# Will this change to a Trainium2 kernel pass its check?

The kernel runs 3 model parts in a row (qformer, siglip, santa) on the 8 cores of one Trainium2 chip. It is written with Tile and Bass and kept as a source tree under src/, which a build step joins into one file. The check builds it, runs it in the instruction-level simulator with the race detector on, and compares the outputs with a reference. The source before the change passes.

## The change

~~~diff
--- a/src/common/norm.py
+++ b/src/common/norm.py
@@ -46,12 +46,12 @@
         fill.pop(0)(s)
     pe.wait(a)
     a = pe.did(chain(nc, var, [(ones[:], sq[:, j, :]) for j in [*range(own), *range(twice)]]))
-    if fill:
-        fill.pop(0)(s)
     act.wait(a)
     a = act.did(nc.scalar.activation(rstd, var, ACT.Ln, scale=1.0 / (128 * n), bias=k.consts.eps(eps)))
     act.wait(a)
     a = act.did(nc.scalar.activation(rstd, rstd, ACT.Exp, scale=-0.5))
+    if fill:
+        fill.pop(0)(s)
     dve.wait(a, g)
     return out, dve.did(nc.vector.tensor_tensor(out, out, over(rstd, n), ALU.mult))
 
--- a/src/common/setup.py
+++ b/src/common/setup.py
@@ -17,6 +17,7 @@
         nc.vector.wait_ge(k.eye_sem, 16)
         s.dve.did(nc.vector.tensor_copy(c.ident[:], c.id32[:]))
         c.fill(k, s)
+        k.warm.fill(k, s)
         heads.zeros(k, s, p)
         s.pool.settle()
         s.pool.did(nc.gpsimd.memset(k.stack3.raw[:], 0.0))
--- /dev/null
+++ b/src/common/warm.py
@@ -0,0 +1,11 @@
+BANK = 7
+class Warm:
+    def __init__(self, put, dtype):
+        self.source = put("warm", [128, 512], dtype)
+    def fill(self, k, s):
+        s.pool.settle()
+        return s.pool.did(k.nc.gpsimd.memset(self.source[:], 1.0))
+def warm(k, n):
+    for _ in range(n):
+        k.nc.tensor.matmul(k.arena.bank(BANK), lhsT=k.consts.ones[:], rhs=k.warm.source[:], start=True, stop=True)
+
--- a/src/qformer/layer.py
+++ b/src/qformer/layer.py
@@ -3,32 +3,38 @@
 from src.common.lines import Section
 from src.common.matmul import blocks_of, fold
 from src.common.out_proj import project
+from src.common.warm import warm
 from src.qformer import cross_attention, heads, inputs, memory, residual, self_attention
 from src.qformer.plan import CROSS, MEMORY, SELF
 ALU = mybir.AluOpType
 BLOCKS = (128, 128, 128)
 def self_half(k, p):
     with Section(k, "q_self") as s:
+        warm(k, 8)
         marks = inputs.turn_x(k, s, p)
-        a = k.stack.turn(k, s, 7)
+        a = k.stack.turn(k, s, 6)
         for line in (s.act, s.dve, s.pool):
             line.wait(a)
         b = heads.mask_bias(k, s, p, "q_b_q", 0)
         s.act.wait(b)
         marks = self_attention.project(k, s, p, marks)
-        own = lambda s: inputs.turn_own(k, s, p, 7, a)
-        fill = [lambda s: memory.turn(k, s, p, own(s))]
+        fill = [lambda s: memory.turn(k, s, p, inputs.turn_own(k, s, p, 6, a))]
         self_attention.run(k, s, p, marks, fill)
     k.x.scatter("mix0", p.mix_got[0][:], p.mix_give[:])
-def out_half(k, p, n, w, names, before=None, fill=()):
-    with Section(k, f"q_out{n}") as s:
-        if before:
-            before(s)
-        ps, a = project(k, s, w, lambda c: p.mix_got[n][:, c, :], 8, 6, 0)
-        residual.close(k, s, p, ps, a, names, fill)
-    k.x.gather(f"x{n}", p.x_all[n][:], p.x_give[:].rearrange("p j t -> p (j t)"))
+def first_out(k, p):
+    with Section(k, "q_out0") as s:
+        keys = lambda b, *tiles: memory.keys(k, s, p, b, tiles)
+        keys(0, 0, 1)
+        ps, a = project(k, s, p.w_o, lambda c: p.mix_got[0][:, c, :], 8, 6, 0)
+        marks = []
+        def rest(s):
+            memory.keys_out(k, s, p, 0, marks[-1])
+            memory.keys_out(k, s, p, 1, keys(1, 0, 1, 2, 3))
+        fill = [lambda s: keys(0, 2), lambda s: marks.append(keys(0, 3)), rest]
+        residual.close(k, s, p, ps, a, ("q_g_a", "q_b_a", None), fill)
+    k.x.gather("x0", p.x_all[0][:], p.x_give[:].rearrange("p j t -> p (j t)"))
+    k.x.scatter("k", p.kT[:], p.k_give[:])
 def values(k, p):
-    k.x.scatter("k", p.kT[:], p.k_give[:])
     with Section(k, "q_values") as s:
         a = k.stack2.turn(k, s, 5)
         s.dve.wait(a)
@@ -48,15 +54,17 @@
         marks = down(k, s, p.w_down, p.hid, marks, 6, BLOCKS, p.y_give, (3, 4, 5))
         s.hand(p.y_give, *marks)
         k.stack3.turn(k, s, 6)
+        warm(k, 12)
     k.x.scatter("y", p.y_got[:], p.y_give[:])
-def first_out(k, p):
-    fill = [lambda s: memory.keys(k, s, p, 1, (0, 1)), lambda s: memory.keys(k, s, p, 1, (2, 3))]
-    out_half(k, p, 0, p.w_o, ("q_g_a", "q_b_a", None), lambda s: memory.keys(k, s, p, 0, range(4)), fill)
-    values(k, p)
 def second_out(k, p):
-    out_half(k, p, 1, p.w_co, ("q_g_c", "q_b_c", "q_b_down"))
+    with Section(k, "q_out1") as s:
+        warm(k, 8)
+        ps, a = project(k, s, p.w_co, lambda c: p.mix_got[1][:, c, :], 8, 6, 0)
+        fill = [lambda s: warm(k, 2), lambda s: warm(k, 3), lambda s: warm(k, 14)]
+        residual.close(k, s, p, ps, a, ("q_g_c", "q_b_c", "q_b_down"), fill)
+    k.x.gather("x1", p.x_all[1][:], p.x_give[:].rearrange("p j t -> p (j t)"))
 def close(k, s, p):
     ps = k.arena.bank(0)[:, 0:192]
     a = s.pe.did(fold(k.nc, k.consts.ident, ps, p.y_got))
-    return residual.close(k, s, p, ps.rearrange("p (j t) -> p j t", t=32), a, ("q_g_m", "q_b_m", None), end=True)
+    return residual.close(k, s, p, ps.rearrange("p (j t) -> p j t", t=32), a, ("q_g_m", "q_b_m", None), [lambda s: warm(k, 2), lambda s: warm(k, 3), lambda s: warm(k, 4)], end=True)
 
--- a/src/qformer/memory.py
+++ b/src/qformer/memory.py
@@ -4,24 +4,24 @@
 def starts(c):
     return c // 2 * 192 + c % 2 * 64
 def turn(k, s, p, free):
-    for bank, (lo, hi) in zip(MEMORY, ((0, 8), (8, 11))):
-        if lo:
-            s.pe.wait(free)
-        ps, ins = turn_blocks(k, [p.mem_nat[:, 128 * j : 128 * j + 128] for j in range(lo, hi)], bank, 128)
+    for lo, hi in ((0, 8), (8, 11)):
+        s.pe.wait(free)
+        ps, ins = turn_blocks(k, [p.mem_nat[:, 128 * j : 128 * j + 128] for j in range(lo, hi)], MEMORY[0], 128)
         a = s.pe.did(ins)
         s.act.wait(a)
-        s.act.did(k.nc.scalar.copy(p.memT[:, lo:hi, :], ps))
+        free = s.act.did(k.nc.scalar.copy(p.memT[:, lo:hi, :], ps))
 def keys(k, s, p, b, tiles):
     nc, ps = k.nc, k.arena.bank(MEMORY[b])
     for t in tiles:
         at, here = starts(4 * b + t), ps[:, 128 * t : 128 * t + 128]
         chain(nc, here, [(p.w_ck[:, j, at : at + 128], p.memT[:, j, :]) for j in range(11)], stop=False)
         ins = nc.tensor.matmul(here, lhsT=p.rows[:, at : 128 + at], rhs=k.consts.ones[0:1, :], start=False, stop=True)
-    if 3 in tiles:
-        a = s.pe.did(ins)
-        s.act.wait(a)
-        a = s.act.did(nc.scalar.copy(p.k_give[:, 4 * b : 4 * b + 4, :], ps.rearrange("p (s r) -> p s r", r=128)))
-        s.hand(MEMORY[b], a)
+    return s.pe.did(ins)
+def keys_out(k, s, p, b, ready):
+    s.act.wait(ready)
+    ps = k.arena.bank(MEMORY[b])
+    a = s.act.did(k.nc.scalar.copy(p.k_give[:, 4 * b : 4 * b + 4, :], ps.rearrange("p (s r) -> p s r", r=128)))
+    s.hand(MEMORY[b], a)
 def values(k, s, p):
     nc = k.nc
     for b, bank in enumerate(MEMORY):
--- a/src/qformer/plan.py
+++ b/src/qformer/plan.py
@@ -1,8 +1,8 @@
 from src.common.arena import BF, F32
 from src.common.attend import Rings
 SELF = Rings(rows=(0, 1), shifted=(2, 3), sums=(5,), outputs=(4,))
-CROSS = Rings(rows=(0, 1), shifted=(2, 3), sums=(5, 7), outputs=(4, 6))
-MEMORY = (6, 7)
+CROSS = Rings(rows=(0, 1), shifted=(2, 3), sums=(5,), outputs=(4, 6))
+MEMORY = (6, 5)
 class Plan:
     def __init__(self, m):
         p = m.early.put
--- a/src/santa/layer.py
+++ b/src/santa/layer.py
@@ -3,7 +3,7 @@
 def turn_keys(k, p):
     with Section(k, "t_keys") as s:
         s.pool.did(k.nc.gpsimd.memset(p.q_got[:, 8:16, :], 0.0))
-        keys.turn(k, s, p, (4, 5, 6, 7))
+        keys.turn(k, s, p, (3, 4, 5, 6))
 def attention_half(k, p):
     dma = k.v_row_sem
     with Section(k, "t_new") as s:
@@ -18,7 +18,7 @@
 def out_half(k, p):
     nc, ones, ident = k.nc, k.consts.ones, k.consts.ident
     with Section(k, "t_out") as s:
-        ps = k.arena.bank(7)[0:96, 0:256]
+        ps = k.arena.bank(0)[0:96, 0:256]
         nc.tensor.matmul(ps, lhsT=ones[0:1, 0:96], rhs=p.rows[:, 128:384], start=True, stop=False)
         res = p.res_got[:].rearrange("p c (b i) -> p (c b) i", i=2)
         for i in range(2):
--- a/src/schedule.py
+++ b/src/schedule.py
@@ -7,6 +7,7 @@
 from src.common.rows_out import natural, store
 from src.common.setup import more_vectors, setup
 from src.common.stream import Stream
+from src.common.warm import Warm
 from src.common.vectors import Columns, Stack
 from src.qformer import layer as qformer
 from src.qformer import load as qformer_load
@@ -43,7 +44,7 @@
         self.stack, self.stack2, self.stack3 = Stack(put, "stack", 21), Stack(put, "stack2", 40), Stack(put, "stack3", 100)
         columns = Columns(self.stack, self.stack2, self.stack3)
         self.col, self.wide = columns.col, columns.wide
-        self.stream = Stream(self)
+        self.stream, self.warm = Stream(self), Warm(put, BF)
         self.y0_all = self.nc.dram_tensor("y0_all", [256, 768], BF)
         self.y1_all = self.nc.dram_tensor("y1_all", [256, 1152], BF)
 def between(k, p, s):
@@ -75,6 +76,7 @@
         st.after(p.mix_got[0])
         qformer_load.cross(k, p, st, pid)
         qformer.first_out(k, p)
+        qformer.values(k, p)
         st.after(p.x_all[0])
         qformer_load.late(k, p, st)
         siglip_load.vectors(k, k.stack3)
--- a/src/siglip/attention.py
+++ b/src/siglip/attention.py
@@ -9,7 +9,7 @@
 def project(k, s, p):
     nc, pe = k.nc, s.pe
     marks = []
-    for i, bank in enumerate((4, 5, 6, 7)):
+    for i, bank in enumerate((4, 5, 6, 3)):
         ps = k.arena.bank(bank)[0:108, 0:256]
         a = pe.did(chain(nc, ps, [(p.w_qkv[:, j, i, :], blocks_of(p.x_all[0], 32, j)) for j in range(9)]))
         bias = k.col(f"s_pack{i}", parts=108)
--- a/src/siglip/layer.py
+++ b/src/siglip/layer.py
@@ -3,6 +3,7 @@
 from src.common.lines import Section
 from src.common.matmul import blocks_of, fold
 from src.common.out_proj import project
+from src.common.warm import warm
 from src.siglip import attention as heads
 from src.siglip import residual
 from src.siglip.config import FF_BLOCKS
@@ -13,6 +14,7 @@
 def attention(k, p):
     with Section(k, "s_attention") as s:
         heads.run(k, s, p)
+        warm(k, 10)
     k.x.scatter("s_mix", p.mix_got[:], p.mix_give[:])
 def out(k, p):
     with Section(k, "s_out") as s:
@@ -27,6 +29,7 @@
         marks = up(k, s, p.w_up, lambda j: blocks_of(p.x_all[1], 32, j), 9, FF_BLOCKS, lambda m: bias(k, m), p.hid, (0, 1, 2))
         marks = down(k, s, p.w_down, p.hid, marks, 9, FF_BLOCKS, p.y_give, (3, 4, 5, 6))
         s.hand(p.y_give, *marks)
+        warm(k, 12)
     k.x.scatter("s_y", p.y_got[:], p.y_give[:])
 def close(k, s, p):
     ps = k.arena.bank(0)[:, 0:288]
--- a/src/siglip/plan.py
+++ b/src/siglip/plan.py
@@ -1,6 +1,6 @@
 from src.common.arena import BF, F32
 from src.common.attend import Rings
-ATTEND = Rings(rows=(0, 1), shifted=(2, 3), sums=(5,), outputs=(6, 7))
+ATTEND = Rings(rows=(0, 1), shifted=(2, 3), sums=(5,), outputs=(6, 4))
 class Plan:
     def __init__(self, m):
         p = m.siglip.put
--- a/src/siglip/residual.py
+++ b/src/siglip/residual.py
@@ -1,5 +1,6 @@
 from concourse import mybir
 from src.common.norm import layer_norm, total
+from src.common.warm import warm
 ALU = mybir.AluOpType
 def enter(k, s, p, y0T, ready):
     nc, wide = k.nc, k.wide
@@ -11,7 +12,7 @@
         s.dve.did(nc.vector.tensor_tensor(p.xb[:, lo:hi, :], y0T[:, 0 : hi - lo, :], wide("s_b_o", 32, lo, hi), ALU.add))
 def middle(k, s, p, ps, ready):
     nc, wide = k.nc, k.wide
-    out, a = layer_norm(k, s, total(k, ps, p.xb, p.r), [ready], 9, 0, 32, 1e-6, lambda lo, hi: wide("s_g_m", 32, lo, hi), 1)
+    out, a = layer_norm(k, s, total(k, ps, p.xb, p.r), [ready], 9, 0, 32, 1e-6, lambda lo, hi: wide("s_g_m", 32, lo, hi), 1, [lambda s: warm(k, 2), lambda s: warm(k, 3), lambda s: warm(k, 14)])
     s.dve.wait(a)
     a = s.dve.did(nc.vector.tensor_tensor(p.x_give[:], out, wide("s_b_m", 32), ALU.add))
     s.hand(p.x_give, a)
~~~

## Review

The diff moves the calls of memory.keys in src/qformer/layer.py, puts the turn of k.stack on bank 6 instead of 7, adds warm matmuls, and moves MEMORY from banks (6, 7) to (6, 5). In which order do the old sections of this file use banks 5, 6 and 7, and where do the stack turns and the scatter of k stand?

~~~text
$ cat -n src/qformer/layer.py | sed -n '1,65p'
1	from concourse import mybir
2	from src.common.ffn import down, up
3	from src.common.lines import Section
4	from src.common.matmul import blocks_of, fold
5	from src.common.out_proj import project
6	from src.qformer import cross_attention, heads, inputs, memory, residual, self_attention
7	from src.qformer.plan import CROSS, MEMORY, SELF
8	ALU = mybir.AluOpType
9	BLOCKS = (128, 128, 128)
10	def self_half(k, p):
11	    with Section(k, "q_self") as s:
12	        marks = inputs.turn_x(k, s, p)
13	        a = k.stack.turn(k, s, 7)
14	        for line in (s.act, s.dve, s.pool):
15	            line.wait(a)
16	        b = heads.mask_bias(k, s, p, "q_b_q", 0)
17	        s.act.wait(b)
18	        marks = self_attention.project(k, s, p, marks)
19	        own = lambda s: inputs.turn_own(k, s, p, 7, a)
20	        fill = [lambda s: memory.turn(k, s, p, own(s))]
21	        self_attention.run(k, s, p, marks, fill)
22	    k.x.scatter("mix0", p.mix_got[0][:], p.mix_give[:])
23	def out_half(k, p, n, w, names, before=None, fill=()):
24	    with Section(k, f"q_out{n}") as s:
25	        if before:
26	            before(s)
27	        ps, a = project(k, s, w, lambda c: p.mix_got[n][:, c, :], 8, 6, 0)
28	        residual.close(k, s, p, ps, a, names, fill)
29	    k.x.gather(f"x{n}", p.x_all[n][:], p.x_give[:].rearrange("p j t -> p (j t)"))
30	def values(k, p):
31	    k.x.scatter("k", p.kT[:], p.k_give[:])
32	    with Section(k, "q_values") as s:
33	        a = k.stack2.turn(k, s, 5)
34	        s.dve.wait(a)
35	        s.dve.did(k.nc.vector.tensor_tensor(p.xb[:], p.xb[:], k.wide("q_b_co", 32), ALU.add))
36	        s.pool.wait(a)
37	        heads.mask_bias(k, s, p, "q_b_cq", 1)
38	        memory.values(k, s, p)
39	    k.x.scatter("v", p.v[:], p.v_give[:])
40	def cross_half(k, p):
41	    with Section(k, "q_cross") as s:
42	        cross_attention.run(k, s, p)
43	    k.x.scatter("mix1", p.mix_got[1][:], p.mix_give[:])
44	def ffn(k, p, beside):
45	    with Section(k, "q_ffn") as s:
46	        beside(s)
47	        marks = up(k, s, p.w_up, lambda j: blocks_of(p.x_all[1], 32, j), 6, BLOCKS, lambda m: k.col("q_b_up", m), p.hid, (0, 1, 2))
48	        marks = down(k, s, p.w_down, p.hid, marks, 6, BLOCKS, p.y_give, (3, 4, 5))
49	        s.hand(p.y_give, *marks)
50	        k.stack3.turn(k, s, 6)
51	    k.x.scatter("y", p.y_got[:], p.y_give[:])
52	def first_out(k, p):
53	    fill = [lambda s: memory.keys(k, s, p, 1, (0, 1)), lambda s: memory.keys(k, s, p, 1, (2, 3))]
54	    out_half(k, p, 0, p.w_o, ("q_g_a", "q_b_a", None), lambda s: memory.keys(k, s, p, 0, range(4)), fill)
55	    values(k, p)
56	def second_out(k, p):
57	    out_half(k, p, 1, p.w_co, ("q_g_c", "q_b_c", "q_b_down"))
58	def close(k, s, p):
59	    ps = k.arena.bank(0)[:, 0:192]
60	    a = s.pe.did(fold(k.nc, k.consts.ident, ps, p.y_got))
61	    return residual.close(k, s, p, ps.rearrange("p (j t) -> p j t", t=32), a, ("q_g_m", "q_b_m", None), end=True)
~~~

The old file turns k.stack2 on bank 5 in q_values (line 33), and the diff now puts MEMORY[1] keys on bank 5 just before it, whose copy is recorded by s.hand. Which classes and functions define Section, hand, did, wait, settle and turn, and in which files do they lie?

~~~text
$ grep -rnE 'class |def (hand|did|wait|settle|turn|needs|take|bank|chain|fold|turn_blocks|layer_norm|project|close|scatter|gather|keys|values|mask_bias)\b|\.hand\(|\.take\(' src
src/schedule.py:24:class Memory:
src/schedule.py:33:class State:
src/common/turn.py:2:def turn_blocks(k, views, bank, rows):
src/common/norm.py:6:class Norm:
src/common/norm.py:16:def layer_norm(k, s, x, ready, own, twice, width, eps, gain, bank, fill=()):
src/common/arena.py:6:class Arena:
src/common/arena.py:28:    def bank(self, i, dtype=F32):
src/common/arena.py:31:class Region:
src/common/lines.py:2:class Line:
src/common/lines.py:5:    def did(self, ins):
src/common/lines.py:9:    def wait(self, *marks):
src/common/lines.py:12:    def settle(self):
src/common/lines.py:15:class Section:
src/common/lines.py:22:    def hand(self, tensor, *marks):
src/common/stream.py:2:class Stream:
src/common/consts.py:4:class Consts:
src/common/vectors.py:3:class Stack:
src/common/vectors.py:15:    def turn(self, k, s, bank):
src/common/vectors.py:20:class Columns:
src/common/matmul.py:1:def chain(nc, out, pairs, start=True, stop=True):
src/common/matmul.py:8:def fold(nc, ident, ps, got):
src/common/out_proj.py:4:def project(k, s, w, mix, n_in, nb, bank):
src/common/exchange.py:2:class Exchanges:
src/common/exchange.py:11:    def gather(self, name, got, given):
src/common/exchange.py:15:    def scatter(self, name, got, given):
src/common/exchange.py:17:    def close(self):
src/common/attend.py:6:class Rings:
src/common/attend.py:82:class Scratch:
src/qformer/self_attention.py:9:def project(k, s, p, ready):
src/qformer/self_attention.py:29:    s.hand(p.mix_give, a)
src/qformer/layer.py:30:def values(k, p):
src/qformer/layer.py:49:        s.hand(p.y_give, *marks)
src/qformer/layer.py:58:def close(k, s, p):
src/qformer/plan.py:6:class Plan:
src/qformer/memory.py:6:def turn(k, s, p, free):
src/qformer/memory.py:14:def keys(k, s, p, b, tiles):
src/qformer/memory.py:24:        s.hand(MEMORY[b], a)
src/qformer/memory.py:25:def values(k, s, p):
src/qformer/heads.py:19:def mask_bias(k, s, p, name, which):
src/qformer/cross_attention.py:13:    s.hand(p.mix_give, a)
(58 lines in all)
~~~

The list put Line and Section in src/common/lines.py, with wait, did, settle and hand. How does a section open and close, what does hand record, and does one section's PE wait for a PSUM copy that the previous section's Activation engine made?

~~~text
$ cat -n src/common/lines.py | sed -n '1,60p'
1	import re
2	class Line:
3	    def __init__(self, engine, sem):
4	        self.engine, self.sem, self.n = engine, sem, 0
5	    def did(self, ins):
6	        ins.then_inc(self.sem, 1)
7	        self.n += 1
8	        return self, self.n
9	    def wait(self, *marks):
10	        for line, n in marks:
11	            self.engine.wait_ge(line.sem, n)
12	    def settle(self):
13	        if self.n:
14	            self.engine.wait_ge(self.sem, self.n)
15	class Section:
16	    def __init__(self, k, name):
17	        self.k, self.name, self.done, self.handed = k, name, {}, set()
18	        nc = k.nc
19	        self.pe, self.act = Line(nc.tensor, k.sems["pe"]), Line(nc.scalar, k.sems["act"])
20	        self.dve, self.pool = Line(nc.vector, k.sems["dve"]), Line(nc.gpsimd, k.sems["pool"])
21	        self.lines = self.pe, self.act, self.dve, self.pool
22	    def hand(self, tensor, *marks):
23	        tensor = self.k.arena.psum[tensor] if isinstance(tensor, int) else tensor
24	        for line, n in marks:
25	            self.done.setdefault((line.sem, n), []).append(tensor[:])
26	        self.handed.add(tensor.name)
27	    def counted(self, sem, total, *tensors):
28	        self.done[(sem, total)] = [t[:] for t in tensors]
29	        self.handed |= {t.name for t in tensors}
30	    def __enter__(self):
31	        self.guard = self.k.tc.tile_critical(name=self.name, done=self.done)
32	        self.guard.__enter__()
33	        return self
34	    def __exit__(self, kind, value, trace):
35	        if kind is None:
36	            body = " ".join(map(str, self.k.nc.cur_bb.bb.instructions))
37	            named = dict.fromkeys(re.findall(r"sym_ap\(([^)]*)\)", body))
38	            tensors = self.k.arena.tensors
39	            rest = [tensors[n][:] for n in named if n in tensors and n not in self.handed]
40	            for line in self.lines:
41	                if line.n:
42	                    self.done.setdefault((line.sem, line.n), []).extend(rest)
43	        return self.guard.__exit__(kind, value, trace)
~~~

The list put Stack.turn at line 15 of src/common/vectors.py, which the diff keeps on bank 5 in q_values. Which waits does turn put on PE before its transpose writes the bank, and which engine copies the result out?

~~~text
$ cat -n src/common/vectors.py | sed -n '1,40p'
1	from src.common.arena import BF, F32
2	from src.common.lines import Section
3	class Stack:
4	    def __init__(self, put, name, rows, dtype=BF):
5	        self.rows, self.used, self.at, self.parts = rows, 0, {}, []
6	        self.raw = put(name + "_raw", [rows, 128], dtype)
7	        self.cols = put(name + "_cols", [128, rows], F32)
8	    def add(self, name, src, rows, width=128, start=0, same_rows=False):
9	        if not same_rows:
10	            self.at[name] = (self.used, rows)
11	            self.used += rows
12	        r0 = self.at[name][0]
13	        assert self.used <= self.rows, name
14	        self.parts.append((self.raw[r0 : r0 + rows, start : start + width], src.rearrange("(r w) -> r w", w=width)))
15	    def turn(self, k, s, bank):
16	        ps = k.arena.bank(bank, BF)[:, 0 : self.rows]
17	        a = s.pe.did(k.nc.tensor.transpose(ps, self.raw[:], k.consts.ident[0 : self.rows, 0 : self.rows]))
18	        s.dve.wait(a)
19	        return s.dve.did(k.nc.vector.tensor_copy(self.cols[:], ps))
20	class Columns:
21	    def __init__(self, *stacks):
22	        self.stacks = stacks
23	    def find(self, name):
24	        return next((st.cols, *st.at[name]) for st in self.stacks if name in st.at)
25	    def col(self, name, i=0, parts=128, start=0):
26	        cols, c, _ = self.find(name)
27	        return cols[start : start + parts, c + i : c + i + 1]
28	    def wide(self, name, width, lo=0, hi=None):
29	        cols, c, rows = self.find(name)
30	        hi = rows if hi is None else hi
31	        return cols[:, c + lo : c + hi].unsqueeze(2).broadcast_to([128, hi - lo, width])
~~~

The list put turn, keys and values in src/qformer/memory.py, which the diff rewrites in part. Which banks does the unchanged values function use after the keys, and which waits stand before its matmuls and its copies?

~~~text
$ cat -n src/qformer/memory.py | sed -n '1,45p'
1	from src.common.matmul import chain
2	from src.common.turn import turn_blocks
3	from src.qformer.plan import MEMORY
4	def starts(c):
5	    return c // 2 * 192 + c % 2 * 64
6	def turn(k, s, p, free):
7	    for bank, (lo, hi) in zip(MEMORY, ((0, 8), (8, 11))):
8	        if lo:
9	            s.pe.wait(free)
10	        ps, ins = turn_blocks(k, [p.mem_nat[:, 128 * j : 128 * j + 128] for j in range(lo, hi)], bank, 128)
11	        a = s.pe.did(ins)
12	        s.act.wait(a)
13	        s.act.did(k.nc.scalar.copy(p.memT[:, lo:hi, :], ps))
14	def keys(k, s, p, b, tiles):
15	    nc, ps = k.nc, k.arena.bank(MEMORY[b])
16	    for t in tiles:
17	        at, here = starts(4 * b + t), ps[:, 128 * t : 128 * t + 128]
18	        chain(nc, here, [(p.w_ck[:, j, at : at + 128], p.memT[:, j, :]) for j in range(11)], stop=False)
19	        ins = nc.tensor.matmul(here, lhsT=p.rows[:, at : 128 + at], rhs=k.consts.ones[0:1, :], start=False, stop=True)
20	    if 3 in tiles:
21	        a = s.pe.did(ins)
22	        s.act.wait(a)
23	        a = s.act.did(nc.scalar.copy(p.k_give[:, 4 * b : 4 * b + 4, :], ps.rearrange("p (s r) -> p s r", r=128)))
24	        s.hand(MEMORY[b], a)
25	def values(k, s, p):
26	    nc = k.nc
27	    for b, bank in enumerate(MEMORY):
28	        ps = k.arena.bank(bank)[:, 0:384]
29	        chain(nc, ps, [(p.memT[:, j, :], p.w_cv[:, j, 384 * b : 384 * b + 384]) for j in range(11)], stop=False)
30	        a = s.pe.did(nc.tensor.matmul(ps, lhsT=k.consts.ones[0:1, :], rhs=p.rows[:, 768 + 384 * b : 1152 + 384 * b], start=False, stop=True))
31	        give = p.v_give[:].rearrange("p (j e) c -> p j e c", e=2)
32	        line, copy = (s.dve, nc.vector.tensor_copy) if b else (s.act, nc.scalar.copy)
33	        line.wait(a)
34	        for e in range(2):
35	            line.did(copy(give[:, 2 * b : 2 * b + 2, e, :], ps.rearrange("p (j c) -> p j c", c=192)[:, :, 64 * e : 64 * e + 128]))
~~~

Stack.turn gives PE no wait and has DVE copy the bank (lines 17 to 19 of vectors.py); memory.values writes MEMORY[1], bank 5 after the change, behind no PE wait (lines 27 to 30). Hazards now: that overwrite; first-bank reuse in memory.turn; the warm tile's bytes and readers; the fill pops; sections' bank order. Does mask_bias, called between, make PE wait?

~~~text
$ cat -n src/qformer/heads.py | sed -n '1,45p'
1	from concourse import mybir
2	ALU = mybir.AluOpType
3	ACT = mybir.ActivationFunctionType
4	def queries(k, s, p, ps, ready, name, which):
5	    nc, act, dve, col, m = k.nc, s.act, s.dve, k.col, k.col("mask")
6	    low, up = slice(0, 64), slice(64, 128)
7	    dve.wait(ready)
8	    a = dve.did(nc.vector.tensor_scalar(p.qz[low, 0, :], ps[low, 0:128], col(name, parts=64), None, ALU.add))
9	    act.wait(ready)
10	    b = act.did(nc.scalar.activation(p.qz[up, 1, :], ps[up, 128:256], ACT.Identity, bias=col(name, parts=64, start=64)))
11	    c = dve.did(nc.vector.tensor_scalar(p.qz[low, 2, :], ps[low, 128:256], col(name, parts=64), m[low, :], ALU.add, ALU.mult))
12	    bias = p.masked_bias[up, which : which + 1]
13	    d = act.did(nc.scalar.activation(p.qz[up, 2, :], ps[up, 0:128], ACT.Identity, bias=bias, scale=m[up, :]))
14	    return [a], [b], [c, d]
15	def zeros(k, s, p):
16	    for rows, u in ((slice(64, 128), 0), (slice(0, 64), 1)):
17	        s.pool.settle()
18	        s.pool.did(k.nc.gpsimd.memset(p.qz[rows, u, :], 0.0))
19	def mask_bias(k, s, p, name, which):
20	    s.pool.settle()
21	    return s.pool.did(k.nc.gpsimd.tensor_tensor(p.masked_bias[:, which : which + 1], k.col(name), k.col("mask"), ALU.mult))
22	def finish(k, s, p):
23	    nc, dve, m = k.nc, s.dve, k.col("mask")
24	    g = p.mix_give[:].rearrange("p s t -> p (s t)")
25	    def run(u, o, r, marks):
26	        dve.wait(*marks)
27	        if u < 2:
28	            rows = slice(64 * u, 64 * u + 64)
29	            return dve.did(nc.vector.tensor_tensor(g[rows, 128 * u : 128 * u + 128], o[rows, :], r[rows, :], ALU.mult))
30	        for rows, cols in ((slice(0, 64), slice(128, 256)), (slice(64, 128), slice(0, 128))):
31	            a = dve.did(nc.vector.scalar_tensor_tensor(g[rows, cols], o[rows, :], m[rows, :], r[rows, :], ALU.mult, ALU.mult))
32	        return a
33	    return run
~~~

The overwrite of bank 5 by PE after a DVE read, seen in vectors.py line 19 and memory.py line 29, needs a semaphore path if the detector judges by order instead of by time. How do the documents say that the race detector judges accesses of different engines, and do they name PSUM banks?

~~~text
$ grep -rnE '[Rr]ace detect|race_detect|happens.before|vector clock|data race' docs
(library or docs, not printed)
~~~

The diff puts a warm tile of 128 by 512 through put in src/schedule.py and the bank numbers go through Arena, defined in src/common/arena.py. Where do a put tile's bytes lie, what limits them, and is each PSUM bank one tensor that sections order among themselves?

~~~text
$ cat -n src/common/arena.py | sed -n '1,60p'
1	from concourse import mybir
2	BF = mybir.dt.bfloat16
3	F32 = mybir.dt.float32
4	SIZE = {BF: 2, F32: 4}
5	SLAB = 206 * 1024
6	class Arena:
7	    def __init__(self, nc):
8	        self.nc = nc
9	        self.base = (nc.sbuf_base + 31) // 32 * 32
10	        self.slab = nc.alloc_sbuf_tensor("slab", [128, SLAB], mybir.dt.uint8)
11	        self.top = 0
12	        self.psum = [nc.alloc_psum_tensor(f"bank{i}", [128, 512], F32) for i in range(8)]
13	        self.tensors = {t.name: t for t in self.psum}
14	    def at(self, name, shape, dtype, offset):
15	        n = SIZE[dtype]
16	        for s in shape[1:]:
17	            n *= s
18	        end = offset + (n + 31) // 32 * 32
19	        assert end <= SLAB, f"{name} ends at {end}, past the slab"
20	        t = self.nc.alloc_sbuf_tensor_at(name, list(shape), dtype, offset=self.base + offset)
21	        self.tensors[t.name] = t
22	        return t, end
23	    def region(self, name, size):
24	        r = Region(self, name, self.top, size)
25	        self.top += size
26	        assert self.top <= SLAB, f"{name} ends at {self.top}"
27	        return r
28	    def bank(self, i, dtype=F32):
29	        ap = self.psum[i][:]
30	        return ap if dtype == F32 else ap.bitcast(dtype)
31	class Region:
32	    def __init__(self, arena, name, start, size):
33	        self.arena, self.name, self.start, self.size, self.top = arena, name, start, size, start
34	    def put(self, name, shape, dtype):
35	        t, self.top = self.arena.at(name, shape, dtype, self.top)
36	        assert self.top <= self.start + self.size, f"{name} ends at {self.top - self.start} of {self.size} in {self.name}"
37	        return t
38	    def again(self, offset=0):
39	        return Region(self.arena, self.name, self.start + offset, self.size - offset)
~~~

The diff moves the last fill pop in layer_norm of src/common/norm.py and hands it three functions in q_out0. How many pops stand in the function, and which PE and Activation waits stand around each?

~~~text
$ cat -n src/common/norm.py | sed -n '1,60p'
1	from concourse import mybir
2	from src.common.arena import BF, F32
3	from src.common.matmul import chain
4	ALU = mybir.AluOpType
5	ACT = mybir.ActivationFunctionType
6	class Norm:
7	    def __init__(self, put):
8	        self.cen, self.out, self.sq = put("n_cen", [128, 288], F32), put("n_out", [128, 288], F32), put("n_sq", [128, 288], BF)
9	        self.near, self.rstd = put("n_near", [128, 288], BF), put("n_rstd", [128, 32], F32)
10	def total(k, ps, xb, r):
11	    def make(view):
12	        out = r[:] if view is None else view
13	        ins = k.nc.vector.tensor_tensor(out, ps, xb[:], ALU.add)
14	        return (out, ins) if view is None else ins
15	    return make
16	def layer_norm(k, s, x, ready, own, twice, width, eps, gain, bank, fill=()):
17	    nc, norm, ones = k.nc, k.norm, k.consts.ones
18	    pe, act, dve, pool = s.pe, s.act, s.dve, s.pool
19	    n = own + twice
20	    view = lambda t, m: t[:, 0 : m * width].rearrange("p (j t) -> p j t", t=width)
21	    over = lambda ap, m: ap.unsqueeze(1).broadcast_to([128, m, width])
22	    cen, sq, out, rstd = view(norm.cen, own), view(norm.sq, own), view(norm.out, n), norm.rstd[:, 0:width]
23	    mean, var = (k.arena.bank(b)[:, 0:width] for b in (bank, bank + 1))
24	    fill, near = list(fill), x
25	    if callable(x):
26	        near, total = view(norm.near, own), x
27	        dve.wait(*ready)
28	        pe.wait(dve.did(total(near)))
29	        x, a = total(None)
30	        dve.wait(dve.did(a))
31	    else:
32	        pe.wait(*ready)
33	    if fill:
34	        fill.pop(0)(s)
35	    a = pe.did(chain(nc, mean, [(ones[:], near[:, j, :]) for j in [*range(own), *range(twice)]]))
36	    dve.wait(a)
37	    centered = dve.did(nc.vector.scalar_tensor_tensor(cen, over(mean, own), -1.0 / (128 * n), x, ALU.mult, ALU.add))
38	    pool.wait(centered)
39	    g = pool.did(nc.gpsimd.tensor_tensor(out[:, 0:own, :], cen, gain(0, own), ALU.mult))
40	    if twice:
41	        pool.settle()
42	        g = pool.did(nc.gpsimd.tensor_tensor(out[:, own:n, :], cen[:, 0:twice, :], gain(own, n), ALU.mult))
43	    dve.settle()
44	    a = dve.did(nc.vector.tensor_tensor(sq, cen, cen, ALU.mult))
45	    if fill:
46	        fill.pop(0)(s)
47	    pe.wait(a)
48	    a = pe.did(chain(nc, var, [(ones[:], sq[:, j, :]) for j in [*range(own), *range(twice)]]))
49	    if fill:
50	        fill.pop(0)(s)
51	    act.wait(a)
52	    a = act.did(nc.scalar.activation(rstd, var, ACT.Ln, scale=1.0 / (128 * n), bias=k.consts.eps(eps)))
53	    act.wait(a)
54	    a = act.did(nc.scalar.activation(rstd, rstd, ACT.Exp, scale=-0.5))
55	    dve.wait(a, g)
56	    return out, dve.did(nc.vector.tensor_tensor(out, out, over(rstd, n), ALU.mult))
~~~

mask_bias holds a Pool settle and a Pool product and no PE wait (heads.py lines 19 to 21); the PSUM page names an error for unordered accesses of two engines to one bank and quadrant at line 206; layer_norm has three pops. Where over src/ do PE waits stand, and which banks do inputs and self_attention take beside bank 6?

~~~text
$ grep -rnE 'pe\.wait|pe\.settle|tensor\.wait_ge|arena\.bank\(|turn_blocks\(' src
src/common/turn.py:2:def turn_blocks(k, views, bank, rows):
src/common/turn.py:5:    ps = k.arena.bank(bank, BF)[:, 0 : n * rows].rearrange("p (j r) -> p j r", r=rows)
src/common/turn.py:12:    ps = k.arena.bank(bank, BF)[0:cols, 0 : 128 * n]
src/common/norm.py:23:    mean, var = (k.arena.bank(b)[:, 0:width] for b in (bank, bank + 1))
src/common/norm.py:28:        pe.wait(dve.did(total(near)))
src/common/norm.py:32:        pe.wait(*ready)
src/common/norm.py:47:    pe.wait(a)
src/common/vectors.py:16:        ps = k.arena.bank(bank, BF)[:, 0 : self.rows]
src/common/ffn.py:8:        ps = k.arena.bank(banks[m % len(banks)])[0:n, 0:256]
src/common/ffn.py:10:            pe.wait(marks[m - len(banks)])
src/common/ffn.py:21:        ps = k.arena.bank(banks[i % len(banks)])[:, 0 : 256 * n]
src/common/ffn.py:23:            pe.wait(marks[i - len(banks)])
src/common/ffn.py:27:                    pe.wait(ready[m])
src/common/out_proj.py:5:    ps = k.arena.bank(bank)[:, 0 : nb * 32].rearrange("p (j t) -> p j t", t=32)
src/common/attend.py:21:        pe.wait(*ready)
src/common/attend.py:25:                pe.wait(read[i - len(rings.rows)])
src/common/attend.py:26:            ps = k.arena.bank(rings.rows[i % len(rings.rows)])[:, 0 : 128 * each]
src/common/attend.py:38:        pe.wait(turned[u])
src/common/attend.py:42:                pe.wait(exped[i - len(rings.shifted)])
src/common/attend.py:43:            ps = k.arena.bank(rings.shifted[i % len(rings.shifted)])[:, 0 : 128 * each]
src/common/attend.py:54:            pe.wait(summed[u - len(rings.sums)])
src/common/attend.py:56:            pe.wait(freed[u - len(rings.outputs)])
src/common/attend.py:57:        total = k.arena.bank(rings.sums[u % len(rings.sums)])[:, 0:128]
src/common/attend.py:59:            pe.wait(exped[u * pieces + c])
src/common/attend.py:66:        pe.wait(*value_marks)
src/common/attend.py:68:        o = k.arena.bank(rings.outputs[u % len(rings.outputs)])[0:parts, 0:128]
src/qformer/self_attention.py:13:    pe.wait(*ready)
src/qformer/layer.py:59:    ps = k.arena.bank(0)[:, 0:192]
src/qformer/inputs.py:9:        ps, ins = turn_blocks(k, [p.x_nat[g][:, 128 * j : 128 * j + 128] for j in range(6)], g, rows)
src/qformer/inputs.py:16:    s.pe.wait(free)
src/qformer/inputs.py:17:    ps, ins = turn_blocks(k, [p.x_own[:, 128 * j : 128 * j + 128] for j in range(6)], bank, 32)
src/qformer/memory.py:9:            s.pe.wait(free)
src/qformer/memory.py:10:        ps, ins = turn_blocks(k, [p.mem_nat[:, 128 * j : 128 * j + 128] for j in range(lo, hi)], bank, 128)
src/qformer/memory.py:15:    nc, ps = k.nc, k.arena.bank(MEMORY[b])
src/qformer/memory.py:28:        ps = k.arena.bank(bank)[:, 0:384]
src/qformer/cross_attention.py:7:    ps = k.arena.bank(5)[:, 0:256]
src/santa/layer.py:21:        ps = k.arena.bank(7)[0:96, 0:256]
src/santa/projections.py:7:    ps = k.arena.bank(2)[:, 0:12]
src/santa/projections.py:11:    ps = k.arena.bank(3)[0:12, 0:128]
src/santa/projections.py:23:        ps = k.arena.bank(4 + h)[:, 0:96]
(51 lines in all)
~~~

The diff adds Warm(put, BF) to State in src/schedule.py, and arena.py lines 19 and 36 refuse a tile past the slab or its region. Which region does put belong to, which size has it, and in which order do the sections run around first_out, values and the loads?

~~~text
$ cat -n src/schedule.py | sed -n '22,84p'
22	from src.siglip.plan import Plan as SiglipPlan
23	NAMES = ("k", "v", "mix0", "x0", "mix1", "x1", "y", "y0", "s_x0", "s_mix", "s_x1", "s_y", "y1", "t_res", "t_h", "t_q", "t_mix", "t_y")
24	class Memory:
25	    def __init__(self, a):
26	        self.kept = a.region("kept", 25 * 1024)
27	        self.early = a.region("early", 42752)
28	        self.outs = a.region("outs", 24576)
29	        self.siglip = a.region("siglip", 29120)
30	        self.santa = a.region("santa", 24576)
31	        self.work = a.region("work", 62 * 1024)
32	        self.last = self.work.again(36 * 1024)
33	class State:
34	    def __init__(self, tc, ins, outs):
35	        self.tc, self.nc, self.ins, self.outs = tc, tc.nc, ins, outs
36	        self.arena = Arena(self.nc)
37	        self.memory = m = Memory(self.arena)
38	        put = m.kept.put
39	        self.sems = {n: tc.alloc_semaphore("line_" + n) for n in ("pe", "act", "dve", "pool")}
40	        self.eye_sem, self.setup_sem, self.v_row_sem = (tc.alloc_semaphore(n) for n in ("eye", "setup", "v_row"))
41	        self.vector_sems = [tc.alloc_semaphore(f"vectors{i}") for i in range(2)]
42	        self.consts, self.norm, self.attn = Consts(self, put), Norm(put), Scratch(put)
43	        self.stack, self.stack2, self.stack3 = Stack(put, "stack", 21), Stack(put, "stack2", 40), Stack(put, "stack3", 100)
44	        columns = Columns(self.stack, self.stack2, self.stack3)
45	        self.col, self.wide = columns.col, columns.wide
46	        self.stream = Stream(self)
47	        self.y0_all = self.nc.dram_tensor("y0_all", [256, 768], BF)
48	        self.y1_all = self.nc.dram_tensor("y1_all", [256, 1152], BF)
49	def between(k, p, s):
50	    with Section(k, "q_end") as sec:
51	        a = qformer.close(k, sec, p)
52	        siglip_residual.enter(k, sec, s, p.y0T, a)
53	    k.x.gather("s_x0", s.x_all[0][:], siglip.flat(s.x_give))
54	    natural(k, "y0_rows", p.y0T, p.y0, 6, (3,))
55	    k.x.gather_rows("y0", k.y0_all[:, :], p.y0[:])
56	def last(k, s, t):
57	    with Section(k, "s_end") as sec:
58	        santa_residual.enter(k, sec, t, s.y1T, siglip.close(k, sec, s))
59	    k.x.gather("t_h", t.h_all[:], siglip.flat(t.h_give))
60	    k.x.scatter("t_res", t.res_got[:], t.res_give[:].rearrange("p (s f) -> p s f", s=8))
61	    natural(k, "y1_rows", s.y1T, s.y1, 9, (4, 5))
62	    k.x.gather_rows("y1", k.y1_all[:, :], s.y1[:])
63	def run(tc, ins, outs):
64	    k = State(tc, ins, outs)
65	    m, st = k.memory, k.stream
66	    p, s, t = QformerPlan(m), SiglipPlan(m), SantaPlan(m)
67	    with tc.manual_schedule():
68	        k.x = Exchanges(k, NAMES, [*p.shared(), *s.shared(), *t.shared(), k.y0_all, k.y1_all])
69	        qformer_load.tokens(k, p, st)
70	        setup(k, p)
71	        pid = k.nc.sync.partition_id()
72	        qformer_load.first(k, p, st, pid)
73	        qformer.self_half(k, p)
74	        more_vectors(k, "vectors2", k.nc.scalar, k.vector_sems[0], k.stack2, qformer_load.later_vectors(k, p, k.stack2))
75	        st.after(p.mix_got[0])
76	        qformer_load.cross(k, p, st, pid)
77	        qformer.first_out(k, p)
78	        st.after(p.x_all[0])
79	        qformer_load.late(k, p, st)
80	        siglip_load.vectors(k, k.stack3)
81	        more_vectors(k, "vectors3", k.nc.sync, k.vector_sems[1], k.stack3, santa_load.vectors(k, t, k.stack3))
82	        qformer.cross_half(k, p)
83	        st.after(p.mix_got[1])
84	        siglip_load.loads(k, s, st)
~~~

The documents grep pointed to docs/trainium-docs/memories/02-psum.md, lines 189 and 206, on accesses of two engines to PSUM. Does the rule judge a missing semaphore order, or an overlap in simulated time, and does engine order within PE count as cover for a reader on DVE?

~~~text
$ cat -n docs/trainium-docs/memories/02-psum.md | sed -n '180,215p'
(library or docs, not printed)
~~~

The PSUM page answers that unordered accesses of two engines to one bank and quadrant are an error by missing order, whatever the bytes. The grep lists no PE wait in memory.values, and chain, which it calls, gets no Line. The put region is kept, 25 * 1024 bytes; its full contents were not read, so that hazard stays open. Does the check report a data race on bank 5?

## Verdict

1. The change moves MEMORY[1] from bank 7 to bank 5 (src/qformer/plan.py). Section q_values still turns k.stack2 on bank 5 (layer.py line 33).
2. Before, memory.values wrote banks 6 and 7, and the turn used bank 5, so the two shared nothing.
3. Now PE transposes into bank 5 (vectors.py line 17), DVE copies it out (line 19), and PE later writes bank 5 for b = 1 (memory.py lines 28 to 30). The mark of the copy goes to DVE and Pool waits (layer.py lines 34 and 36). mask_bias adds a Pool product; its settle issues no wait here, since Pool has no earlier mark in this section (heads.py lines 19 to 21, lines.py lines 12 to 14). No PE wait stands in memory.values.
4. The twelve matmuls of bank 6 stand between on PE and likely leave the copy time to finish, but they order nothing. 02-psum.md line 206 says the detector raises on unordered accesses of two engines to one bank and quadrant. This risk weighs most, and it fires.
5. memory.turn now reuses bank 6 for both halves, but each half waits for free, and the second waits for the Activation copy (diff). inputs.py line 16 makes PE wait before the turn_blocks of line 17. Likely closed.
6. layer_norm has three pops, matching the three fills (norm.py lines 34, 46, 50 before the change).
7. Open: whether the warm tile, 128 by 512 in BF, fits region kept (schedule.py line 26); the SigLIP and Santa bank moves. Both weigh less.

Forecast: data race.

## The check

~~~text
tile_stack_qformer_siglip_santa.py: 42 modules, 1274 lines
E   concourse.bass_interp.WorkerRaceCondition: Worker process crashed during simulation: 1 (exit code 1), 2 (exit code 1), 3 (exit code 1), 4 (exit code 1), 5 (exit code 1), 6 (exit code 1), 7 (exit code 1), 8 (exit code 1)
E   Worker 1 raised bass_rust.PsumBankConflict: PSUM bank conflict (core 0): PE WRITE(bank5) and the earlier DVE READ(bank5) both use PSUM bank 5, partitions 0-31, and nothing orders them: the earlier instruction is DVE instruction #28 and engine PE is only synchronized with DVE instructions through #24. Two engines may not access one 2048-byte PSUM bank within the same 32-partition quadrant at the same time, reads included and whether or not their bytes overlap (here partitions 0-127 on DVE and 0-127 on PE): the bank is one single-ported RAM per partition and the hardware does not arbitrate. On trn2 the NEFF runs to completion and NRT reports TRAINIUM_NC_ERROR_TYPE_PSUM_COLLISION (NRT_EXEC_COMPLETED_WITH_ERR, code 1004), a colliding read can return corrupted data and a colliding Activation or DVE write is mostly dropped; measured for every pairing of a PE write, an Activation read or write and a DVE read or write in one block, clean across quadrants and across banks. Order the two with a semaphore wait, or put them on different banks. (neuron-cc's scheduler fences such pairs, in a p
E   Prior Instruction I-695 : DVE TensorCopy wait:S[DMAHOSTGEN1_88]>=16 out=[dt.float32@timed_kernel/stack2_cols_110_set:[[40, 128], [1, 40]]] in=[dt.bfloat16@bank5_set:[[1024, 128], [1, 40]]]  update:S[line_dve]++1 layer=timed_kernel
E   Current Instruction I-715 :  PE Matmult out=[dt.float32@bank5_set:[[512, 128], [1, 384]]] in=[dt.bfloat16@timed_kernel/w_cv_120_set+384:[[8448, 128], [1, 384]], dt.bfloat16@timed_kernel/memT_132_set:[[1408, 128], [1, 128]]] start_tensor_calc=True stop_tensor_calc=False tile_size=(128, 128) tile_position=(0, 0)  layer=timed_kernel
E   Prior READ AP: PhysicalAccessPattern(ap=[[1024, 128], [1, 40]], offset=0, dtype=dt.bfloat16, dynamic_ap_info=None, memref='bank5', memsetref='bank5_set', shape_register=None, bass_ap=None)
E   Current WRITE AP: PhysicalAccessPattern(ap=[[512, 128], [1, 384]], offset=0, dtype=dt.float32, dynamic_ap_info=None, memref='bank5', memsetref='bank5_set', shape_register=None, bass_ap=None)
E   Prior Instruction Traceback:
E     File "test_sim_stack_qformer_siglip_santa.py", line 1161, in test_tile_stack_qformer_siglip_santa
E       _rtest()
E     File "test_sim_stack_qformer_siglip_santa.py", line 867, in test_tile_stack_qformer_siglip_santa
E       _ret = tile_stack_qformer_siglip_santa_kernel(tc, ins, outs)
E     File "src/main.py:13, in tile_stack_qformer_siglip_santa_kernel
E       schedule__run(tc, ins, outs)
E     File "src/schedule.py:79, in schedule__run
E       qformer_layer__values(k, p)
E     File "src/qformer/layer.py:39, in qformer_layer__values
E       a = k.stack2.turn(k, s, 5)
E     File "src/common/vectors.py:19, in turn
E       return s.dve.did(k.nc.vector.tensor_copy(self.cols[:], ps))
E   Current Instruction Traceback:
E     File "test_sim_stack_qformer_siglip_santa.py", line 1161, in test_tile_stack_qformer_siglip_santa
E       _rtest()
E     File "test_sim_stack_qformer_siglip_santa.py", line 867, in test_tile_stack_qformer_siglip_santa
E       _ret = tile_stack_qformer_siglip_santa_kernel(tc, ins, outs)
E     File "src/main.py:13, in tile_stack_qformer_siglip_santa_kernel
E       schedule__run(tc, ins, outs)
E     File "src/schedule.py:79, in schedule__run
E       qformer_layer__values(k, p)
E     File "src/qformer/layer.py:44, in qformer_layer__values
E       qformer_memory__values(k, s, p)
E     File "src/qformer/memory.py:29, in qformer_memory__values
E       common_matmul__chain(nc, ps, [(p.memT[:, j, :], p.w_cv[:, j, 384 * b : 384 * b + 384]) for j in range(11)], stop=False)
E     File "src/common/matmul.py:4, in common_matmul__chain
E       ins = nc.tensor.matmul(out, lhsT=lhsT, rhs=rhs, start=start and i == 0, stop=stop and i == last)
E   (The other workers' errors are in this exception's `raised`, and on stderr.)
1 failed
~~~

## Finding the cause

The message answers yes: a race on bank 5, between the DVE copy of Stack.turn and the PE chain of memory.values, with PE synchronized with DVE through 24 and not 28. One way is to move the turn of k.stack2 to a bank that the rest of q_values leaves alone. Which norm banks does residual.close use, and where do other turns and Rings stand?

~~~text
$ grep -rnE 'layer_norm\(|\.turn\(|Rings\(|MEMORY|, BANK|BANK =|project\(|turn_blocks\(' src
src/common/turn.py:2:def turn_blocks(k, views, bank, rows):
src/common/norm.py:16:def layer_norm(k, s, x, ready, own, twice, width, eps, gain, bank, fill=()):
src/common/warm.py:1:BANK = 7
src/common/out_proj.py:4:def project(k, s, w, mix, n_in, nb, bank):
src/qformer/self_attention.py:9:def project(k, s, p, ready):
src/qformer/layer.py:8:from src.qformer.plan import CROSS, MEMORY, SELF
src/qformer/layer.py:15:        a = k.stack.turn(k, s, 6)
src/qformer/layer.py:20:        marks = self_attention.project(k, s, p, marks)
src/qformer/layer.py:21:        fill = [lambda s: memory.turn(k, s, p, inputs.turn_own(k, s, p, 6, a))]
src/qformer/layer.py:28:        ps, a = project(k, s, p.w_o, lambda c: p.mix_got[0][:, c, :], 8, 6, 0)
src/qformer/layer.py:39:        a = k.stack2.turn(k, s, 5)
src/qformer/layer.py:56:        k.stack3.turn(k, s, 6)
src/qformer/layer.py:62:        ps, a = project(k, s, p.w_co, lambda c: p.mix_got[1][:, c, :], 8, 6, 0)
src/qformer/inputs.py:9:        ps, ins = turn_blocks(k, [p.x_nat[g][:, 128 * j : 128 * j + 128] for j in range(6)], g, rows)
src/qformer/inputs.py:17:    ps, ins = turn_blocks(k, [p.x_own[:, 128 * j : 128 * j + 128] for j in range(6)], bank, 32)
src/qformer/plan.py:3:SELF = Rings(rows=(0, 1), shifted=(2, 3), sums=(5,), outputs=(4,))
src/qformer/plan.py:4:CROSS = Rings(rows=(0, 1), shifted=(2, 3), sums=(5,), outputs=(4, 6))
src/qformer/plan.py:5:MEMORY = (6, 5)
src/qformer/memory.py:3:from src.qformer.plan import MEMORY
src/qformer/memory.py:9:        ps, ins = turn_blocks(k, [p.mem_nat[:, 128 * j : 128 * j + 128] for j in range(lo, hi)], MEMORY[0], 128)
src/qformer/memory.py:14:    nc, ps = k.nc, k.arena.bank(MEMORY[b])
src/qformer/memory.py:22:    ps = k.arena.bank(MEMORY[b])
src/qformer/memory.py:24:    s.hand(MEMORY[b], a)
src/qformer/memory.py:27:    for b, bank in enumerate(MEMORY):
src/qformer/residual.py:7:    out, mark = layer_norm(k, s, total(k, ps, p.xb, p.r), [ready], 6, 0, 32, 1e-5, lambda lo, hi: wide(gain, 32, lo, hi), 1, fill)
src/santa/layer.py:6:        keys.turn(k, s, p, (3, 4, 5, 6))
src/santa/residual.py:7:    out, a = layer_norm(k, s, y1T[:, :, 0:12], [first], 9, 7, 12, 1e-5, lambda lo, hi: wide("t_g_a", 12, lo, hi), 1, [lambda s: tokens(12, 32)])
src/siglip/layer.py:22:        ps, a = project(k, s, p.w_o, lambda c: got[:, c, :], 16, 9, 0)
src/siglip/plan.py:3:ATTEND = Rings(rows=(0, 1), shifted=(2, 3), sums=(5,), outputs=(6, 4))
src/siglip/attention.py:9:def project(k, s, p):
src/siglip/attention.py:33:    marks = project(k, s, p)
src/siglip/residual.py:7:    out, a = layer_norm(k, s, y0T[:], [ready], 6, 3, 32, 1e-6, lambda lo, hi: wide("s_g_a", 32, lo, hi), 2)
src/siglip/residual.py:15:    out, a = layer_norm(k, s, total(k, ps, p.xb, p.r), [ready], 9, 0, 32, 1e-6, lambda lo, hi: wide("s_g_m", 32, lo, hi), 1, [lambda s: warm(k, 2), lambda s: warm(k, 3), lambda s: warm(k, 14)])
~~~

The banks that follow q_values matter to a move of the turn, and cross_attention.py line 7 was listed with bank 5. Which banks does the cross section touch first, and on which engines?

~~~text
$ cat -n src/qformer/cross_attention.py | sed -n '1,20p'
1	from src.common.attend import attend
2	from src.common.matmul import blocks_of, chain
3	from src.qformer import heads
4	from src.qformer.config import SCALE
5	from src.qformer.plan import CROSS
6	def run(k, s, p):
7	    ps = k.arena.bank(5)[:, 0:256]
8	    a = s.pe.did(chain(k.nc, ps, [(p.w_cq[:, j, :], blocks_of(p.x_all[0], 32, j)) for j in range(6)]))
9	    marks = heads.queries(k, s, p, ps, a, "q_b_cq", 1)
10	    kT = p.kT[:].rearrange("p r c -> p (r c)")
11	    units = [(p.qz[:, u, :], kT, marks[u]) for u in range(3)]
12	    a = attend(k, s, units, 8, (lambda u, t: p.v[:, t, :], []), SCALE, CROSS, k.attn.views(3, 8), heads.finish(k, s, p))
13	    s.hand(p.mix_give, a)
~~~

The traceback names src/qformer/layer.py line 39 in the changed tree for the turn. What do the lines around it look like now, so that a patch can copy whole lines that occur once?

~~~text
$ cat -n src/qformer/layer.py | sed -n '8,60p'
8	from src.qformer.plan import CROSS, MEMORY, SELF
9	ALU = mybir.AluOpType
10	BLOCKS = (128, 128, 128)
11	def self_half(k, p):
12	    with Section(k, "q_self") as s:
13	        warm(k, 8)
14	        marks = inputs.turn_x(k, s, p)
15	        a = k.stack.turn(k, s, 6)
16	        for line in (s.act, s.dve, s.pool):
17	            line.wait(a)
18	        b = heads.mask_bias(k, s, p, "q_b_q", 0)
19	        s.act.wait(b)
20	        marks = self_attention.project(k, s, p, marks)
21	        fill = [lambda s: memory.turn(k, s, p, inputs.turn_own(k, s, p, 6, a))]
22	        self_attention.run(k, s, p, marks, fill)
23	    k.x.scatter("mix0", p.mix_got[0][:], p.mix_give[:])
24	def first_out(k, p):
25	    with Section(k, "q_out0") as s:
26	        keys = lambda b, *tiles: memory.keys(k, s, p, b, tiles)
27	        keys(0, 0, 1)
28	        ps, a = project(k, s, p.w_o, lambda c: p.mix_got[0][:, c, :], 8, 6, 0)
29	        marks = []
30	        def rest(s):
31	            memory.keys_out(k, s, p, 0, marks[-1])
32	            memory.keys_out(k, s, p, 1, keys(1, 0, 1, 2, 3))
33	        fill = [lambda s: keys(0, 2), lambda s: marks.append(keys(0, 3)), rest]
34	        residual.close(k, s, p, ps, a, ("q_g_a", "q_b_a", None), fill)
35	    k.x.gather("x0", p.x_all[0][:], p.x_give[:].rearrange("p j t -> p (j t)"))
36	    k.x.scatter("k", p.kT[:], p.k_give[:])
37	def values(k, p):
38	    with Section(k, "q_values") as s:
39	        a = k.stack2.turn(k, s, 5)
40	        s.dve.wait(a)
41	        s.dve.did(k.nc.vector.tensor_tensor(p.xb[:], p.xb[:], k.wide("q_b_co", 32), ALU.add))
42	        s.pool.wait(a)
43	        heads.mask_bias(k, s, p, "q_b_cq", 1)
44	        memory.values(k, s, p)
45	    k.x.scatter("v", p.v[:], p.v_give[:])
46	def cross_half(k, p):
47	    with Section(k, "q_cross") as s:
48	        cross_attention.run(k, s, p)
49	    k.x.scatter("mix1", p.mix_got[1][:], p.mix_give[:])
50	def ffn(k, p, beside):
51	    with Section(k, "q_ffn") as s:
52	        beside(s)
53	        marks = up(k, s, p.w_up, lambda j: blocks_of(p.x_all[1], 32, j), 6, BLOCKS, lambda m: k.col("q_b_up", m), p.hid, (0, 1, 2))
54	        marks = down(k, s, p.w_down, p.hid, marks, 6, BLOCKS, p.y_give, (3, 4, 5))
55	        s.hand(p.y_give, *marks)
56	        k.stack3.turn(k, s, 6)
57	        warm(k, 12)
58	    k.x.scatter("y", p.y_got[:], p.y_give[:])
59	def second_out(k, p):
60	    with Section(k, "q_out1") as s:
~~~

The files answer the bank question: CROSS and q_cross come after q_values, residual.close passes norm bank 1 and so takes 1 and 2, project in q_out0 takes 0, and memory.values takes MEMORY, banks 6 and 5. Bank 4 is an output ring of SELF and CROSS, and q_values does not use it. Does the check pass with the turn on bank 4?

The check names a PsumBankConflict on bank 5 between the DVE TensorCopy of Stack.turn (vectors.py line 19) and the first matmul of chain in memory.values (memory.py line 29). In section q_values, PE transposes k.stack2 into bank 5 and DVE copies it to stack2_cols; the copy is DVE instruction 28. The change to plan.py, MEMORY = (6, 5) in place of (6, 7), makes the b = 1 round of memory.values write that same bank. The mark of the copy is awaited by DVE and Pool (layer.py lines 40 and 42 of the changed tree), not by PE, which is synchronized with DVE through 24. The order of PE alone does not cover the DVE read. Before, that round went to bank 7, and in q_values the turn had bank 5 to itself.

~~~diff
--- a/src/qformer/layer.py
+++ b/src/qformer/layer.py
@@ -36,7 +36,7 @@
     k.x.scatter("k", p.kT[:], p.k_give[:])
 def values(k, p):
     with Section(k, "q_values") as s:
-        a = k.stack2.turn(k, s, 5)
+        a = k.stack2.turn(k, s, 4)
         s.dve.wait(a)
         s.dve.did(k.nc.vector.tensor_tensor(p.xb[:], p.xb[:], k.wide("q_b_co", 32), ALU.add))
         s.pool.wait(a)
~~~

The check likely passes: in q_values the turn has bank 4 to itself, the values keep banks 6 and 5, bank 4 was last used in q_self, and q_cross, which uses bank 4 again, is a later section. The unread SigLIP and Santa bank moves are the remaining risk.

~~~text
tile_stack_qformer_siglip_santa.py: 42 modules, 1274 lines
Relative error of output 0 in the simulator: 3.462e-03
Relative error of output 1 in the simulator: 4.529e-03
Relative error of output 2 in the simulator: 5.235e-03
1 passed
~~~

## Why

The change to src/qformer/plan.py made MEMORY (6, 5) instead of (6, 7), while section q_values still turned k.stack2 on bank 5. There PE transposes into the bank and DVE copies it to stack2_cols (src/common/vectors.py, lines 17 and 19); then the second round of memory.values makes PE write bank 5. DVE and Pool wait for the mark of that copy, but PE does not. The check raised PsumBankConflict on this pair: the copy was DVE instruction 28, and PE was synchronized with DVE through 24 only. Moving just the turn to bank 4 made the check pass, with MEMORY still (6, 5).

In q_values, with no PE wait on the DVE copy, the turn failed on a bank that memory.values wrote afterwards, and held on a bank that memory.values left alone.

Read before the verdict: src/qformer/layer.py:1-65, src/common/lines.py:1-60, src/common/vectors.py:1-40, src/qformer/memory.py:1-45, src/qformer/heads.py:1-45, src/common/arena.py:1-60, src/common/norm.py:1-60, src/schedule.py:22-84, docs/trainium-docs/memories/02-psum.md:180-215.
